# Will this change to a Trainium2 kernel pass its check?

The kernel runs 3 model parts in a row (wan, longf, mobilellm) on the 8 cores of one Trainium2 chip. It is written with Tile and Bass and kept as a source tree under src/, which a build step joins into one file. The check builds it, runs it in the instruction-level simulator with the race detector on, and compares the outputs with a reference. The source before the change passes.

## The change

~~~diff
--- a/src/schedule.py
+++ b/src/schedule.py
@@ -14,7 +14,7 @@
 from src.wan import weights as w_weights
 from src.wan.tokens import own, rows_of
 FIRST, LAST = w_plan.STAGES[0], m_plan.STAGES[-1]
-GROUPS_OF_LOADS = ("load_a", "load_c0", "load_x0", "load_x1", "load_x2", "load_b", "load_c", "load_d", "load_e", "load_f", "load_g", "load_h", "load_i", "load_j", "load_k", "load_l")
+GROUPS_OF_LOADS = ("load_a", "load_c0", *(f"load_x{i}" for i in range(4)), "load_b", "load_c", "load_d", "load_e", "load_f", "load_g", "load_h", "load_i", "load_j", "load_k", "load_l")
 def begin(kit):
     sync, act = (kit.nc.sync, kit.pid_sp), (kit.nc.scalar, kit.pid_act)
     with section(kit, "loads") as s:
@@ -23,6 +23,9 @@
         s.prefetch(1, kit.nc.scalar)
         s.prefetch(1, kit.nc.sync)
         norm.load(kit, s, 1, act, sync)
+        norm.load(kit, s, 2, act, sync)
+        mod.load_vectors(kit, s, kit.nc.sync)
+        consts.load_halves(kit, s, kit.nc.sync)
 def late_loads(kit):
     with section(kit, "late loads") as s:
         s.load("load_e", kit.sb["x_own"], own(kit.sb["x_own"], kit.ins["wan_x"], kit.pid_sp))
@@ -39,8 +42,8 @@
         w_bias.load_late(kit, s, kit.nc.sync)
     w_attention.run(kit)
     late_loads(kit)
-    mod.gates(kit)
     cross.run(kit)
+    mod.spread(kit)
     cross_output.run(kit)
     with section(kit, "longf loads") as s:
         w_bias.load_down(kit, s)
--- a/src/wan/memkv.py
+++ b/src/wan/memkv.py
@@ -2,7 +2,7 @@
 from src.wan import config as C
 from src.wan.bias import bias_row
 def feature_major(kit):
-    return kit.sb["x_half0"][:, 0, :].rearrange("p (k f) -> p k f", f=128)
+    return kit.sb["x_tile0"][:].rearrange("p (k f) -> p k f", f=128)
 def project(kit, s, name, psum):
     mem_t = feature_major(kit)
     bias_row(kit, psum, f"b_{name}")
@@ -25,7 +25,7 @@
         s.act.did(nc.scalar.activation(feature_major(kit)[:, 4 * q:4 * q + 4, :], kit.bank16(4 + q)[:, 0:512].rearrange("p (a b) -> p a b", a=4), ACT.Copy))
         s.touch(s.act, 4 + q)
     s.finish(s.pe, sb["mem"], sb["ident"])
-    s.finish(s.act, sb["x_half0"])
+    s.finish(s.act, sb["x_tile0"])
 def keys(kit, s, psum):
     nc, sb = kit.nc, kit.sb
     project(kit, s, "ck", psum)
--- a/src/wan/mod.py
+++ b/src/wan/mod.py
@@ -87,28 +87,37 @@
             s.finish(s.dve, sb["mod_b"], sb["mod_b_row"])
             s.finish(s.pe, sb["cond"], sb["ident_f"])
 def sums(kit, s):
-    nc, sb, psum = kit.nc, kit.sb, kit.bank(0)[:, 0:48]
+    nc, sb, psum, dve = kit.nc, kit.sb, kit.bank(0)[:, 0:48], s.dve
     for i in range(2):
         add_up(kit, s, sb["mod_b_rows"][:, i, :], psum[:, 24 * i:24 * i + 24])
-    s.dve.after(s.pe)
+    dve.after(s.pe)
     order = lambda x, names: x.rearrange(f"p ({names} b) -> p t i b", t=2, i=2)
-    n = s.dve.did(nc.vector.tensor_tensor(
+    dve.did(nc.vector.tensor_tensor(
         out=order(sb["mod"][:, 24:72], "t i"), in0=order(psum, "i t"), in1=order(sb["vecs"][:, 24:72], "t i"), op=ALU.add))
+    dve.after(dve)
+    n = dve.did(nc.vector.tensor_copy(sb["gate_cols"][:], sb["mod"][:, 24:36]))
+    dve.did(nc.vector.tensor_scalar(out=sb["mod"][:, 48:60], in0=sb["mod"][:, 48:60], scalar1=1.0, scalar2=None, op0=ALU.add))
     s.finish(s.pe, sb["halves"], sb["mod_b_rows"])
+    s.finish(dve, sb["mod"], sb["vecs"])
     return n
-def gates(kit):
+def gates(kit, s, ready):
+    nc, sb, (pe, act) = kit.nc, kit.sb, (s.pe, s.act)
+    pe.after(s.dve, ready)
+    for b in range(12):
+        out = kit.bank(b // 4)[:, b % 4 * 128:b % 4 * 128 + 128]
+        last = nc.tensor.matmul(out, lhsT=sb["gate_cols"][:, b:b + 1].to_broadcast([128, 128]), rhs=sb["ident"][:], start=True, stop=True)
+    act.after(pe, pe.did(last))
+    for c in range(3):
+        act.did(nc.scalar.activation(sb["gate2"][:, c * 512:c * 512 + 512], kit.bank(c), ACT.Copy))
+    n, rows = act.n, kit.bank(3)[0:12, 0:128]
+    act.after(pe, pe.did(nc.tensor.transpose(rows, sb["mod"][:, 60:72], sb["ident_f"][:])))
+    act.did(nc.scalar.activation(sb["gate_rows"][:], rows, ACT.Copy))
+    s.finish(act, sb["gate_rows"], sb["gate2"])
+    s.finish(pe, sb["mod"], sb["gate_cols"], sb["ident_f"])
+    return n
+def spread(kit):
     nc, sb = kit.nc, kit.sb
-    with section(kit, "wan gates") as s:
-        pe, dve, psum = s.pe, s.dve, kit.bank(1)[0:12, 0:256]
-        pe.after(dve, sums(kit, s))
-        for a, at in enumerate((24, 60)):
-            last = nc.tensor.transpose(psum[:, 128 * a:128 * a + 128], sb["mod"][:, at:at + 12], sb["ident_f"][:])
-        s.finish(dve, sb["gate_rows"], kit.ps[0], n=empty_rows(kit, dve, sb["gate_rows"][:], psum, (pe, pe.did(last))))
-        dve.did(nc.vector.tensor_scalar(out=sb["mod"][:, 48:60], in0=sb["mod"][:, 48:60], scalar1=1.0, scalar2=None, op0=ALU.add))
-        s.finish(dve, sb["mod"], sb["vecs"])
-        s.finish(pe, sb["mod"], sb["ident_f"])
-    line = nc.dram_tensor("wan_gates", [2, C.D], BF)
-    nc.sync.dma_start(out=line[:, :].rearrange("a (b f) -> b a f", f=128), in_=sb["gate_rows"][:])
-    for a, name in enumerate(("gate2", "gate5")):
-        nc.sync.dma_start(out=sb[name][:], in_=line[a, :].partition_broadcast(128))
+    line = nc.dram_tensor("wan_gate", [1, C.D], BF)
+    nc.sync.dma_start(out=line[0, :].rearrange("(b f) -> b f", f=128), in_=sb["gate_rows"][:])
+    nc.sync.dma_start(out=sb["gate5"][:], in_=line[0, :].partition_broadcast(128))
 
--- a/src/wan/norm.py
+++ b/src/wan/norm.py
@@ -5,20 +5,19 @@
 from src.common.warm import warm
 from src.wan import bias, config as C, mod
 from src.wan.tokens import half
-def load(kit, s, i, *queues, count=1):
-    x = kit.sb[f"x_half{i // 2}"]
+def load(kit, s, i, *queues):
+    x = kit.sb[f"x_tile{i}"]
     for j, (engine, pid) in enumerate(queues):
-        parts = half(x[:, i % 2:i % 2 + count, :], kit.ins["wan_x"], pid % 2, i, count)
-        s.load(f"load_x{i}", x, parts[j::len(queues)], engine)
+        s.load(f"load_x{i}", x, half(x[:].unsqueeze(1), kit.ins["wan_x"], pid % 2, i, 1)[j::len(queues)], engine)
 def load_rope(kit, s, engine, pid):
     for name in ("cos", "sin"):
         s.load("load_d", kit.sb[name], half(kit.sb[name], kit.ins[f"wan_{name}"], pid % 2, 0, 4), engine)
 def tile(kit, i):
-    return kit.sb[f"x_half{i // 2}"][:, i % 2, :]
+    return kit.sb[f"x_tile{i}"][:]
 class Measure:
     def __init__(self, kit, s):
         self.kit, self.s, self.roots = kit, s, {}
-        self.st = [kit.sb[f"ln_stat{i // 2}"][:, 21 * (i % 2):21 * (i % 2) + 21] for i in range(C.TILES)]
+        self.st = [kit.sb[f"ln_stat{i}"][:] for i in range(C.TILES)]
     def look(self, i):
         for c in range(3):
             stats(self.s, tile(self.kit, i), self.st[i], c, 3)
@@ -39,22 +38,20 @@
             nc.scalar.preload_act_table_set(EXP_SET)
             rows = mod.first(kit, s)
             s.sp.after(s.act, rows)
-            load(kit, s, 2, (nc.sync, kit.pid_sp), (nc.scalar, kit.pid_act), count=2)
-            mod.load_vectors(kit, s, nc.sync)
-            consts.load_halves(kit, s, nc.sync)
+            load(kit, s, 3, (nc.sync, kit.pid_sp), (nc.scalar, kit.pid_act))
             bias.load(kit, s)
             s.prefetch(2)
             for i in range(2):
                 x.root(i, x.look(i))
                 x.divide(i)
-            s.arrived(s.pe, "load_a")
             mod.vectors(kit, s)
             bias.load_gains(kit, s)
             load_rope(kit, s, nc.sync, kit.pid_sp)
             s.load("load_b", sb["mem"], [(sb["mem"][:], kit.ins["wan_mem"][:, :])])
             consts.load_pick(kit, s, nc.sync, kit.pid_sp)
-            s.finish(s.dve, sb["ln_stat0"], sb["x_half0"])
-            s.finish(s.act, sb["ln_stat0"], sb["eps6"])
+            stats = [sb[f"ln_stat{i}"] for i in range(2)]
+            s.finish(s.dve, *stats, *(sb[f"x_tile{i}"] for i in range(2)))
+            s.finish(s.act, *stats, sb["eps6"])
 class Turned:
     def __init__(self, kit, s):
         self.kit, self.s, self.turned, self.emptied, self.free = kit, s, {}, {}, {}
@@ -93,9 +90,10 @@
         self.s.pe.after(*self.emptied[b, k])
     def finish(self):
         s, sb = self.s, self.kit.sb
-        s.finish(s.pe, sb["x_half0"], sb["x_half1"], sb["ident"], sb["ident_f"], sb["halves"], sb["mod_a_rows"], sb["heat"])
-        s.finish(s.dve, sb["mod"], sb["h_t0"], sb["h_t1"], sb["x_half1"], sb["ln_stat1"])
-        s.finish(s.act, sb["mod"], sb["h_t0"], sb["h_t1"], sb["ln_stat1"], sb["eps6"])
+        stats = [sb[f"ln_stat{i}"] for i in (2, 3)]
+        s.finish(s.pe, *(sb[f"x_tile{i}"] for i in range(C.TILES)), sb["ident"], sb["ident_f"], sb["halves"], sb["mod_a_rows"], sb["heat"])
+        s.finish(s.dve, sb["mod"], sb["h_t0"], sb["h_t1"], *(sb[f"x_tile{i}"] for i in (2, 3)), *stats)
+        s.finish(s.act, sb["mod"], sb["h_t0"], sb["h_t1"], *stats, sb["eps6"])
 def rope_tables(kit, s):
     nc, sb = kit.nc, kit.sb
     for a in range(2):
--- a/src/wan/output.py
+++ b/src/wan/output.py
@@ -1,5 +1,5 @@
 from src.common.base import ACT, ALU
-from src.wan import config as C
+from src.wan import config as C, mod
 from src.wan.wide import Wide, blocks, cut, turn
 ORDER = [3 * g + h for h in range(3) for g in range(4)]
 PARTS = ((5, 0, 512), (6, 512, 512), (7, 1024, 256), (4, 1280, 256))
@@ -8,11 +8,15 @@
     return kit.sb[f"mix_all{k % 3}"][:, 2 * (k // 3):2 * (k // 3) + 2, :]
 def run(kit, s, queries):
     nc, sb, (pe, dve, act) = kit.nc, kit.sb, (s.pe, s.dve, s.act)
+    summed = mod.sums(kit, s)
+    w = Wide(kit, s, "o", PARTS, ORDER, lambda k: block(kit, k))
+    w.bias()
+    w.all(0, 2)
+    gated = mod.gates(kit, s, summed)
     s.claim(dve, sb["x1"], sb["x1_b"], sb["q2"], *(sb[f"q2_t{c}"] for c in range(3)))
     s.claim(act, *(sb[f"x1_t{c}"] for c in range(3)), sb["cq"], sb["p2"], sb["p2_t"])
-    w = Wide(kit, s, "o", PARTS, ORDER, lambda k: block(kit, k))
-    w.bias()
-    w.all(0, 8)
+    w.all(2, 8)
+    dve.after(act, gated)
     ends = [w.end(i, 8) for i in range(len(PARTS))]
     w.drop(hold=True)
     s.refill(pe, ends[0])
--- a/src/wan/plan.py
+++ b/src/wan/plan.py
@@ -6,7 +6,7 @@
     ("vec_rows", [93, 128], BF, "w_mod", "w_ln"), ("vecs", [128, 93], F32, "w_mod", "w_up"),
     ("mod_a", [128, 12], F32, "w_mod", "w_ln"), ("mod_a_row", [12, 1, 128], F32, "w_mod", "w_q"), ("mod_a_rows", [96, 1, 128], F32, "w_mod", "w_q"),
     ("mod_b", [128, 24], F32, "w_attn", "w_attn"), ("mod_b_row", [12, 2, 128], F32, "w_attn", "w_mix"), ("mod_b_rows", [96, 2, 128], F32, "w_attn", "w_o"),
-    ("gate_rows", [12, 2, 128], BF, "w_o", "w_cross"),
+    ("gate_rows", [12, 128], BF, "w_o", "w_co"), ("gate_cols", [128, 12], BF, "w_o", "w_o"),
     ("mod", [128, 72], F32, "w_mod", "w_co"),
     ("mem", [128, D], BF, "w_mod", "w_q"), 
     ("mk", [128, G], BF, "w_qkv", "w_qkv"), ("memkv", [128, 6, 128], BF, "w_qkv", "w_o"),
@@ -14,7 +14,7 @@
     ("brow", [128, D], BF, "w_attn", "w_cq"), ("brow_g", [128, 768], BF, "w_mod", "w_qkv"),
     ("g_q", [128, G], BF, "w_mod", "w_qkv"), ("g_k", [128, G], BF, "w_mod", "w_qkv"), ("g_ck", [128, G], BF, "w_mod", "w_qkv"),
     ("g_cq", [128, D], BF, "w_attn", "w_cq"),
-    ("x_half0", [128, 2, D], BF, "w_mod", "w_qkv"), ("x_half1", [128, 2, D], BF, "w_mod", "w_q"), *((f"ln_stat{j}", [128, 42], F32, "w_mod", "w_q") for j in range(2)), *((f"h_t{b}", [128, KT, 256], BF, "w_q", "w_qkv") for b in range(2)),
+    *((f"x_tile{i}", [128, D], BF, "w_mod", "w_q" if i else "w_qkv") for i in range(TILES)), *((f"ln_stat{i}", [128, 21], F32, "w_mod", "w_q") for i in range(TILES)), *((f"h_t{b}", [128, KT, 256], BF, "w_q", "w_qkv") for b in range(2)),
     ("cos", [128, TILES, 64], BF, "w_mod", "w_q"), ("sin", [128, TILES, 64], BF, "w_mod", "w_q"),
     ("cos2", [128, TILES, 64, 2], BF, "w_q", "w_qkv"), ("sin2", [128, TILES, 64, 2], BF, "w_q", "w_qkv"),
     ("raw", [128, 2, G], BF, "w_q", "w_qkv"), ("rope_a", [128, 2, G], BF, "w_q", "w_qkv"), ("rope_b", [128, 2, G], BF, "w_q", "w_qkv"),
@@ -28,7 +28,7 @@
     ("prob_wide", [128, 3, 1024], BF, "w_attn", "w_attn"), ("prob_t_wide", [128, 3, 1024], BF, "w_attn", "w_attn"),
     ("diag", [128, 3, 2, 128], BF, "w_attn", "m_attn"), ("att_stat", [128, 24], F32, "w_attn", "m_attn"),
     *((f"mix{h}", [128, 8, 64], BF, "w_attn", "w_mix") for h in range(3)), *((f"mix_all{h}", [128, 8, 64], BF, "w_attn", "w_o") for h in range(3)),
-    ("x_own", [128, D], BF, "w_attn", "w_o"), ("gate2", [128, D], BF, "w_attn", "w_o"), ("gate5", [128, D], BF, "w_attn", "l_o"),
+    ("x_own", [128, D], BF, "w_attn", "w_o"), ("gate2", [128, D], BF, "w_o", "w_o"), ("gate5", [128, D], BF, "w_co", "l_o"),
     ("x1", [128, D], F32, "w_o", "w_up"), ("b_co", [128, D], BF, "w_attn", "w_o"), ("b_down", [128, D], BF, "w_up", "w_up"), ("x1_b", [128, D], BF, "w_o", "w_o"), *((f"x1_t{c}", [128, 4, 128], BF, "w_o", "w_cq") for c in range(3)),
     ("q2", [128, D], BF, "w_o", "w_cq"), *((f"q2_t{c}", [128, 4, 128], BF, "w_o", "w_cross") for c in range(3)), ("cq", [128, 4], F32, "w_o", "w_cross"),
     ("p2", [128, H, 256], BF, "w_o", "w_cross"), ("p2_t", [128, 2 * H, 128], BF, "w_o", "w_cross"),
--- a/src/wan/qkv.py
+++ b/src/wan/qkv.py
@@ -61,15 +61,16 @@
             pe, act, dve = s.pe, s.act, s.dve
             tables = norm.rope_tables(kit, s)
             s.claim(s.pool, sb["sum_k_row"])
-            ready, seen = tiles.begin(), x.look(2)
+            x.root(2, x.look(2))
+            ready, seen = tiles.begin(), x.look(3)
             act.after(act, ready)
             for k in range(BY_ACT):
                 tiles.modulate(0, k, act)
-            x.root(2, seen)
+                if k == 2:
+                    x.root(3, seen)
             dve.after(act, ready)
             for k in range(BY_ACT, C.KT):
                 tiles.modulate(0, k, dve)
-            x.root(3, x.look(3))
             for i in (2, 3):
                 x.divide(i)
             divided = dve.n
@@ -127,7 +128,7 @@
             rotated_all(kit, s, "g_q")
             s.finish(act, sb["v_own"], sb["rstd"], sb["eps6"])
             s.finish(dve, sb["rstd"], sb["diag_k"], sb["ident"])
-            s.finish(pe, sb["x_half0"], sb["sum_k_rows"], sb["pick_k"], kit.ps[3])
+            s.finish(pe, sb["x_tile0"], sb["sum_k_rows"], sb["pick_k"], kit.ps[3])
 def diagonal(kit, s, out, column):
     return s.dve.did(kit.nc.vector.tensor_scalar(out=out, in0=kit.sb["ident"][:], scalar1=column, scalar2=None, op0=ALU.mult))
 def feature_major(kit, s, which, name, banks, diag, ready=(), free=()):
@@ -183,5 +184,5 @@
             s.touch(act, 7)
             s.finish(act, sb["memkv"], sb["eps6"], rstd)
             s.finish(dve, sb["diag_q"], sb["diag_m"], rstd)
-            s.finish(pe, sb["h_t0"], sb["h_t1"], sb["ones_sq"], sb["brow_g"], sb["x_half0"], sb["rot"], sb["sum_rows"], sb["pick"], sb["ident"], sb["mk"], sb["diag_k"], sb["diag_q"], sb["diag_m"], *kit.ps)
+            s.finish(pe, sb["h_t0"], sb["h_t1"], sb["ones_sq"], sb["brow_g"], sb["x_tile0"], sb["rot"], sb["sum_rows"], sb["pick"], sb["ident"], sb["mk"], sb["diag_k"], sb["diag_q"], sb["diag_m"], *kit.ps)
 
~~~

## Review

The diff moves mod.sums into run of src/wan/output.py, ahead of a Wide matmul, and puts the new mod.gates between the parts of that matmul. Which banks, claims and finishes does that run use?

~~~text
$ cat -n src/wan/output.py | sed -n '1,60p'
1	from src.common.base import ACT, ALU
2	from src.wan import config as C
3	from src.wan.wide import Wide, blocks, cut, turn
4	ORDER = [3 * g + h for h in range(3) for g in range(4)]
5	PARTS = ((5, 0, 512), (6, 512, 512), (7, 1024, 256), (4, 1280, 256))
6	TURNS = (3, 5, 6)
7	def block(kit, k):
8	    return kit.sb[f"mix_all{k % 3}"][:, 2 * (k // 3):2 * (k // 3) + 2, :]
9	def run(kit, s, queries):
10	    nc, sb, (pe, dve, act) = kit.nc, kit.sb, (s.pe, s.dve, s.act)
11	    s.claim(dve, sb["x1"], sb["x1_b"], sb["q2"], *(sb[f"q2_t{c}"] for c in range(3)))
12	    s.claim(act, *(sb[f"x1_t{c}"] for c in range(3)), sb["cq"], sb["p2"], sb["p2_t"])
13	    w = Wide(kit, s, "o", PARTS, ORDER, lambda k: block(kit, k))
14	    w.bias()
15	    w.all(0, 8)
16	    ends = [w.end(i, 8) for i in range(len(PARTS))]
17	    w.drop(hold=True)
18	    s.refill(pe, ends[0])
19	    ready = []
20	    for i, end in enumerate(ends):
21	        cols = w.columns(i)
22	        dve.after(pe, end)
23	        dve.did(nc.vector.tensor_tensor(out=sb["x1"][:, cols], in0=w.psum(i), in1=sb["gate2"][:, cols], op=ALU.mult))
24	        s.touch(dve, PARTS[i][0])
25	        dve.after(dve)
26	        ready.append(dve.did(nc.vector.tensor_tensor(out=sb["x1_b"][:, cols], in0=sb["x1"][:, cols], in1=sb["x_own"][:, cols], op=ALU.add)))
27	    turned = {}
28	    def turned_part(c, k, count, part, last):
29	        p = kit.bank16(TURNS[c])
30	        pe.after(dve, ready[part])
31	        n = turn(kit, s, k, sb["x1_b"], p[:, 128 * (k % 4):], count)
32	        if last:
33	            act.after(pe, n)
34	            turned[c] = act.did(nc.scalar.activation(sb[f"x1_t{c}"][:], blocks(p), ACT.Copy))
35	            s.touch(act, TURNS[c])
36	    turned_part(0, 0, 4, 0, True)
37	    queries.bias()
38	    turned_part(1, 4, 4, 1, True)
39	    pe.after(act, turned[0])
40	    queries.all(0, 2)
41	    turned_part(2, 8, 2, 2, False)
42	    turned_part(2, 10, 2, 3, True)
43	    dve.after(dve)
44	    for c in range(3):
45	        dve.did(nc.vector.tensor_tensor(out=sb["x1"][:, cut(c)], in0=sb["x1"][:, cut(c)], in1=sb["x_own"][:, cut(c)], op=ALU.add))
46	    dve.after(dve)
47	    for c in range(3):
48	        dve.did(nc.vector.tensor_tensor(out=sb["x1"][:, cut(c)], in0=sb["x1"][:, cut(c)], in1=sb["b_co"][:, cut(c)], op=ALU.add))
49	    s.finish(dve, sb["x1"], sb["x_own"], sb["gate2"], sb["b_co"])
50	    s.finish(pe, *(sb[f"mix_all{h}"] for h in range(3)), sb["x1_b"])
51	    s.finish(act, *(sb[f"x1_t{c}"] for c in range(3)))
52	    return turned
~~~

Lines 5-52 of src/wan/output.py put the Wide parts in banks 4 to 7 and claim x1, q2, p2 and others, while the diff adds no claim for gate2, gate_rows or gate_cols. Where are claim, finish, touch, after and the other section methods defined?

~~~text
$ grep -rnE 'def (claim|finish|touch|after|did|arrived|section|refill|bank|bank16|prefetch|load|begin|place|free|take)\b|^class ' src
src/wan/down.py:34:class Own:
src/wan/down.py:59:    def finish(self):
src/wan/norm.py:8:def load(kit, s, i, *queues, count=1):
src/wan/norm.py:18:class Measure:
src/wan/norm.py:58:class Turned:
src/wan/norm.py:61:    def begin(self):
src/wan/norm.py:70:    def bank(self, b, k):
src/wan/norm.py:94:    def finish(self):
src/wan/bias.py:3:def load(kit, s):
src/wan/cross.py:6:class Cross:
src/wan/mod.py:71:class Second:
src/wan/wide.py:3:class Wide:
src/mobilellm/project.py:4:class Tiles:
src/mobilellm/project.py:61:    def begin(self):
src/mobilellm/project.py:87:    def finish(self):
src/mobilellm/enter.py:6:def load(kit, s, engine):
src/mobilellm/hidden.py:6:class Hidden:
src/schedule.py:18:def begin(kit):
src/common/base.py:17:class Kit:
src/common/base.py:21:    def bank(self, b):
src/common/base.py:25:    def bank16(self, b):
src/common/arena.py:14:def place(rows, stages, base, far):
src/common/arena.py:38:class Arena:
src/common/lines.py:2:class Line:
src/common/lines.py:5:    def did(self, inst, by=1):
src/common/lines.py:9:    def after(self, line, n=None):
src/common/lines.py:11:class Section:
src/common/lines.py:17:    def finish(self, line, *tensors, n=None):
src/common/lines.py:19:    def claim(self, line, *tensors):
src/common/lines.py:21:    def touch(self, line, *banks):
src/common/lines.py:24:    def load(self, group, tensor, parts, engine=None, reads=()):
src/common/lines.py:32:    def arrived(self, line, group):
src/common/lines.py:48:    def refill(self, line=None, n=None, upto=None, pace=None):
src/common/lines.py:59:    def prefetch(self, count, engine=None):
src/common/lines.py:83:def section(kit, name):
src/common/stream.py:4:class Load:
src/common/stream.py:21:class Stream:
src/common/stream.py:46:    def free(self, upto):
src/common/attend.py:3:class Part:
src/common/attend.py:7:class Unit:
(50 lines in all)
~~~

The grep placed Section with claim, finish, touch, load and arrived in src/common/lines.py. How does a section order a first use of a tensor whose memory another tensor held, and how are banks handed over between sections?

~~~text
$ cat -n src/common/lines.py | sed -n '1,80p'
1	from contextlib import contextmanager
2	class Line:
3	    def __init__(self, engine, sem):
4	        self.engine, self.sem, self.n = engine, sem, 0
5	    def did(self, inst, by=1):
6	        inst.then_inc(self.sem, by)
7	        self.n += by
8	        return self.n
9	    def after(self, line, n=None):
10	        self.engine.wait_ge(line.sem, line.n if n is None else n)
11	class Section:
12	    def __init__(self, kit):
13	        nc, sem = kit.nc, kit.sems
14	        self.kit, self.done, self.loaded, self.read, self.groups, self.touched, self.recent = kit, {}, {}, {}, {}, {}, []
15	        self.pe, self.dve, self.act = Line(nc.tensor, sem["pe"]), Line(nc.vector, sem["dve"]), Line(nc.scalar, sem["act"])
16	        self.pool, self.sp = Line(nc.gpsimd, sem["pool"]), Line(nc.sync, sem["sp"])
17	    def finish(self, line, *tensors, n=None):
18	        self.done.setdefault((line.sem, line.n if n is None else n), []).extend(t[:] for t in tensors)
19	    def claim(self, line, *tensors):
20	        line.engine.clobber_nop([line.engine.lower_ap(t[:]) for t in tensors])
21	    def touch(self, line, *banks):
22	        for bank in banks:
23	            self.touched[line.sem, bank // 2] = line.n
24	    def load(self, group, tensor, parts, engine=None, reads=()):
25	        engine = engine or self.kit.nc.sync
26	        sem = self.kit.sems[group]
27	        entry = self.groups.setdefault(group, [sem, 0, []])
28	        for dst, src in parts:
29	            engine.dma_start(out=dst, in_=src).then_inc(sem, 16)
30	            entry[1] += 16
31	        entry[2] += [tensor, *reads]
32	    def arrived(self, line, group):
33	        line.engine.wait_ge(*self.groups[group][:2])
34	    def weights(self, name, line=None):
35	        stream = self.kit.stream
36	        slot = stream.slot(name)
37	        if slot in self.loaded:
38	            (line or self.pe).engine.wait_ge(stream.sems[slot], self.loaded[slot])
39	        return stream.get(name)
40	    def drop(self, name, line=None, n=None, hold=False):
41	        stream, line = self.kit.stream, line or self.pe
42	        self.read[stream.slot(name)] = (line, line.n if n is None else n)
43	        stream.release(name)
44	        if not hold:
45	            self.refill()
46	    def release(self, name):
47	        self.kit.stream.release(name)
48	    def refill(self, line=None, n=None, upto=None, pace=None):
49	        stream = self.kit.stream
50	        if line:
51	            self.sp.after(line, n)
52	        while (slot := stream.free(upto)) is not None:
53	            if slot in self.read:
54	                self.sp.after(*self.read[slot])
55	            if pace and len(self.recent) >= pace:
56	                self.sp.engine.wait_ge(*self.recent[-pace])
57	            self.loaded[slot] = stream.issue(self.loaded.get(slot, 0))
58	            self.recent.append((stream.sems[slot], self.loaded[slot]))
59	    def prefetch(self, count, engine=None):
60	        stream = self.kit.stream
61	        for _ in range(count):
62	            slot = stream.free(None)
63	            self.loaded[slot] = stream.issue(engine=engine)
64	    def keep(self, *names, line=None):
65	        stream, line = self.kit.stream, line or self.pe
66	        for name in names:
67	            self.read[stream.slot(name)] = (line, line.n)
68	    def close(self):
69	        stream = self.kit.stream
70	        for slot, (line, n) in self.read.items():
71	            if slot not in self.loaded:
72	                self.finish(line, stream.slots[slot], n=n)
73	        for (sem, pair), n in self.touched.items():
74	            self.done.setdefault((sem, n), []).append(self.kit.ps[pair][:])
75	        for line in (self.pe, self.dve, self.act, self.pool, self.sp):
76	            if line.n:
77	                self.done.setdefault((line.sem, line.n), [])
78	        for sem, n, tensors in self.groups.values():
79	            self.done.setdefault((sem, n), []).extend(t[:] for t in tensors)
80	        for slot, n in self.loaded.items():
~~~

The same grep placed the bank accessors in Kit and the placement in src/common/arena.py; its lines do not yet show what dtype and width a bank view has. Which shape and dtype do bank and bank16 return?

~~~text
$ cat -n src/common/base.py | sed -n '1,60p'
1	from concourse import bass, mybir
2	BF, F32, U8 = mybir.dt.bfloat16, mybir.dt.float32, mybir.dt.uint8
3	ALU, ACT, AX = mybir.AluOpType, mybir.ActivationFunctionType, mybir.AxisListType
4	PE, DVE, SCALAR, POOL, SP = (
5	    mybir.EngineType.PE, mybir.EngineType.DVE, mybir.EngineType.Activation, mybir.EngineType.Pool, mybir.EngineType.SP,
6	)
7	CORES = 8
8	GROUPS = [list(range(CORES))]
9	EXP_SET, RSQRT_SET = "natural_log_exp_and_others", "abs_reciprocal_sqrt_and_small"
10	HEADS_FROM = 2
11	SIZE = {BF: 2, F32: 4, U8: 1}
12	def nbytes(shape, dtype):
13	    n = SIZE[dtype]
14	    for d in shape[1:]:
15	        n *= d
16	    return n
17	class Kit:
18	    def __init__(self, tc, ins, outs):
19	        self.tc, self.nc, self.ins, self.outs = tc, tc.nc, ins, outs
20	        self.sb, self.stream, self.turn, self.collected = None, None, 0, 0
21	    def bank(self, b):
22	        return self.ps[b // 2][:, (b % 2) * 512:(b % 2) * 512 + 512]
23	    def pair(self, p):
24	        return self.ps[p][:, :]
25	    def bank16(self, b):
26	        return self.bank(b).bitcast(BF)
27	def head_group(pid):
28	    return (pid + 6 - HEADS_FROM) % 6
29	def ds(start, size):
30	    return bass.ds(start, size)
~~~

src/common/base.py lines 21-26 give bank b 512 columns of pair b // 2. Lines 48-80 of src/common/lines.py show touch releasing pairs with counts; the hand-over itself lies further down. What does the section entry and close do in order?

~~~text
$ cat -n src/common/lines.py | sed -n '80,130p'
80	        for slot, n in self.loaded.items():
81	            self.done.setdefault((stream.sems[slot], n), []).append(stream.slots[slot][:])
82	@contextmanager
83	def section(kit, name):
84	    s = Section(kit)
85	    with kit.tc.tile_critical(name=name, done=s.done):
86	        yield s
87	        s.close()
~~~

In src/wan/output.py the argument queries is multiplied at lines 37-40, and the diff's gates uses banks 0 to 3. Which code builds queries, calls output.run, and names PARTS or banks for them in src/wan?

~~~text
$ grep -rnE 'output\.run|Wide\(|PARTS =|queries|kit\.ps\b|add_up|empty_rows' src
src/wan/down.py:17:    s.finish(s.pe, kit.sb["hid"], kit.ps[2])
src/wan/down.py:31:                s.finish(line, sb[f"part{half}"], kit.ps[2 * half])
src/wan/tokens.py:2:PARTS = ((0, 32, 512, 1024), (32, 8, 384, 512), (40, 24, 0, 384))
src/wan/query.py:7:    return Wide(kit, s, "cq", [(c, 512 * c, 512) for c in range(3)], list(range(C.KT)), lambda k: kit.sb[f"x1_t{k // 4}"][:, k % 4, :])
src/wan/cross.py:86:        scored = query.project(kit, s, x, w, output.run(kit, s, w))
src/wan/cross.py:118:        s.finish(s.pe, sb["memkv_all"], sb["p2"], sb["p2_t"], sb["heat"], *(sb[f"q2_t{c}"] for c in range(3)), *(sb[f"cmix{c}"] for c in range(3)), *kit.ps)
src/wan/cross.py:123:    return Wide(kit, s, "co", CO, list(range(C.KT)), lambda k: kit.sb[f"cmix{k // 4}"][:, k % 4, :], opened)
src/wan/output.py:5:PARTS = ((5, 0, 512), (6, 512, 512), (7, 1024, 256), (4, 1280, 256))
src/wan/output.py:9:def run(kit, s, queries):
src/wan/output.py:13:    w = Wide(kit, s, "o", PARTS, ORDER, lambda k: block(kit, k))
src/wan/output.py:37:    queries.bias()
src/wan/output.py:40:    queries.all(0, 2)
src/wan/cross_output.py:63:            s.finish(pe, *(sb[f"cmix{c}"] for c in range(3)), sb["x2_h"], sb["ident"], sb["heat"], *kit.ps)
src/wan/mod.py:30:def empty_rows(kit, line, rows, psum, n):
src/wan/mod.py:32:def add_up(kit, s, rows, psum):
src/wan/mod.py:40:    s.finish(act, kit.ps[3])
src/wan/mod.py:48:    s.finish(s.dve, sb["vecs"], kit.ps[3])
src/wan/mod.py:56:    n = empty_rows(kit, act, sb["mod_a_row"][:], rows, (pe, turn_cols(kit, s, sb["mod_a"][:], rows)))
src/wan/mod.py:57:    s.finish(act, sb["mod_a"], sb["mod_a_row"], kit.ps[2])
src/wan/mod.py:86:            self.freed[7] = empty_rows(kit, s.dve, sb["mod_b_row"][:], self.rows, (s.pe, self.turned))
src/wan/mod.py:92:        add_up(kit, s, sb["mod_b_rows"][:, i, :], psum[:, 24 * i:24 * i + 24])
src/wan/mod.py:106:        s.finish(dve, sb["gate_rows"], kit.ps[0], n=empty_rows(kit, dve, sb["gate_rows"][:], psum, (pe, pe.did(last))))
src/wan/up.py:50:        s.finish(act, sb["hid"], sb["vecs"], *kit.ps)
src/wan/memkv.py:35:    s.finish(s.act, sb["square"], sb["ssq"], kit.ps[3])
src/wan/memkv.py:38:    s.finish(s.dve, sb["mk"], sb["g_ck"], kit.ps[3])
src/wan/qkv.py:100:def queries(kit):
src/wan/qkv.py:103:        with section(kit, "wan queries") as s:
src/wan/qkv.py:130:            s.finish(pe, sb["x_half0"], sb["sum_k_rows"], sb["pick_k"], kit.ps[3])
src/wan/qkv.py:186:            s.finish(pe, sb["h_t0"], sb["h_t1"], sb["ones_sq"], sb["brow_g"], sb["x_half0"], sb["rot"], sb["sum_rows"], sb["pick"], sb["ident"], sb["mk"], sb["diag_k"], sb["diag_q"], sb["diag_m"], *kit.ps)
src/mobilellm/down.py:28:        s.finish(s.dve, kit.ps[3], sb["m_part_oth"])
src/mobilellm/down.py:49:                s.finish(line, sb["m_part"], kit.ps[0])
src/mobilellm/output.py:49:            s.finish(dve, kit.ps[1], kit.ps[2], kit.ps[3], sb["m_x1"])
src/mobilellm/output.py:51:            s.finish(pe, sb["m_mix_a_all"], sb["m_mix_b_all"], sb["m_yo"], sb["m_x1"], sb["m_sq"], sb["m_xg"], sb["ident"], sb["ident_f"], sb["ones_sq"], *kit.ps)
src/mobilellm/up.py:42:            s.finish(dve, kit.ps[b])
src/mobilellm/up.py:50:        s.finish(act, sb["m_gate"], sb["m_sg"], sb["m_norm"], sb["l_vecs"], sb["eps6"], sb["m_xr"], kit.ps[2])
src/schedule.py:36:    qkv.queries(kit)
src/schedule.py:44:    cross_output.run(kit)
src/schedule.py:61:            ready, taken = l_output.run(kit, s)
src/schedule.py:72:    m_output.run(kit)
src/schedule.py:88:        kit.ps = kit.sb.ps
(51 lines in all)
~~~

Grep hits show queries in banks 0 to 2 (src/wan/query.py line 7) and TURNS puts the first turned part in bank 3, where gates puts its row transpose, whose copy comes after the count that gates returns. The hazards are the bank 3 overwrite, the reuse of banks 0 to 2, the unclaimed gate2 memory, and the moved loads and their waits. Does Wide add any wait on the scalar engine?

~~~text
$ cat -n src/wan/wide.py | sed -n '1,60p'
1	from src.wan import config as C
2	from src.wan.bias import bias_row
3	class Wide:
4	    def __init__(self, kit, s, name, parts, order, lhs, opened=False):
5	        self.kit, self.s, self.name, self.parts, self.order, self.lhs, self.opened, self.views = kit, s, name, parts, order, lhs, opened, {}
6	    def psum(self, i):
7	        return self.kit.bank(self.parts[i][0])[:, 0:self.parts[i][2]]
8	    def columns(self, i):
9	        return slice(self.parts[i][1], self.parts[i][1] + self.parts[i][2])
10	    def bias(self):
11	        for i, (_, first, n) in enumerate(self.parts):
12	            bias_row(self.kit, self.psum(i), f"b_{self.name}", first, n)
13	        self.opened = True
14	    def step(self, i, j):
15	        if j // 2 not in self.views:
16	            self.views[j // 2] = self.s.weights(f"w_{self.name}{j // 2}")
17	        w = self.views[j // 2][:, j % 2, self.columns(i)]
18	        return self.kit.nc.tensor.matmul(self.psum(i), lhsT=self.lhs(self.order[j]), rhs=w, start=j == 0 and not self.opened, stop=j == C.KT - 1)
19	    def all(self, lo, hi):
20	        for j in range(lo, hi):
21	            for i in range(len(self.parts)):
22	                self.step(i, j)
23	    def end(self, i, first):
24	        for j in range(first, C.KT):
25	            last = self.step(i, j)
26	        return self.s.pe.did(last)
27	    def drop(self, hold=False, first=0):
28	        for i in range(first, C.KT // 2):
29	            self.s.drop(f"w_{self.name}{i}", hold=hold)
30	def turn(kit, s, k, src, psum, count=4):
31	    for j in range(count):
32	        last = kit.nc.tensor.transpose(psum[:, j * 128:(j + 1) * 128], src[:, (k + j) * 128:(k + j + 1) * 128], kit.sb["ident"][:])
33	    return s.pe.did(last)
34	def cut(c, n=512):
35	    return slice(c * n, (c + 1) * n)
36	def blocks(psum, n=4):
37	    return psum[:, 0:128 * n].rearrange("p (a b) -> p a b", a=n)
~~~

The section lines show tile_critical closing with the done counts. Line 86 of src/wan/cross.py calls output.run as an argument of query.project. What stands on the tensor and scalar engines of that section before and after that call, and does it order bank 3?

~~~text
$ cat -n src/wan/cross.py | sed -n '66,120p'
66	        self.s.touch(dve, 2)
67	    def values(self, g):
68	        pe, dve, sb = self.s.pe, self.s.dve, self.kit.sb
69	        o = self.kit.bank((4, 6, 5)[g])
70	        pe.after(self.s.act, self.exped[min(g, 1)])
71	        pe.after(self.s.act, self.emptied[g][0])
72	        for j in range(4):
73	            h = 4 * g + j
74	            if j == 2:
75	                pe.after(dve, self.emptied[g][1])
76	            for t in range(2):
77	                last = pe.engine.matmul(o[:, j * 128:(j + 1) * 128], lhsT=sb["memkv_all"][:, 2 * (h // 3) + t, 3 + h % 3, :], rhs=sb["p2_t"][:, 2 * h + t, :], start=t == 0, stop=t == 1)
78	        dve.after(pe, pe.did(last))
79	        self.mixed[g] = dve.did(dve.engine.tensor_copy(sb[f"cmix{g}"][:], blocks(o)))
80	        self.s.touch(dve, (4, 6, 5)[g])
81	        self.s.finish(dve, sb[f"cmix{g}"])
82	def run(kit):
83	    sb = kit.sb
84	    with section(kit, "wan output and cross-attention") as s:
85	        x, w = Cross(kit, s), query.sums(kit, s)
86	        scored = query.project(kit, s, x, w, output.run(kit, s, w))
87	        co = sums(kit, s)
88	        warm(kit, s, 2, 6)
89	        x.exp(0, *x.topped[:2])
90	        ready = x.diagonals(0)
91	        x.top(2, scored)
92	        s.dve.after(s.dve)
93	        x.topped.append(x.scale(2))
94	        x.exp(1, x.topped[2])
95	        x.turn(0, ready)
96	        warm(kit, s, 5, 4)
97	        x.exp(2, x.topped[3])
98	        ready = x.diagonals(1)
99	        x.values(0)
100	        x.turn(1, ready)
101	        s.pe.after(s.dve, x.mixed[0])
102	        s.pe.after(s.act, x.exped[1])
103	        for j in range(3):
104	            co.step(0, j)
105	        ready = x.diagonals(2)
106	        x.values(1)
107	        s.pe.after(s.act, x.exped[2])
108	        co.step(0, 3)
109	        co.step(1, 0)
110	        co.step(2, 0)
111	        x.turn(2, ready)
112	        co.step(1, 1)
113	        co.step(2, 1)
114	        x.values(2)
115	        s.keep("w_co0", "w_co1")
116	        s.finish(s.dve, sb["stat"], sb["diag4"], sb["cq"])
117	        s.finish(s.act, sb["p2"], sb["p2_t"])
118	        s.finish(s.pe, sb["memkv_all"], sb["p2"], sb["p2_t"], sb["heat"], *(sb[f"q2_t{c}"] for c in range(3)), *(sb[f"cmix{c}"] for c in range(3)), *kit.ps)
119	        s.finish(s.dve, sb["p2_t"], sb["ident"], *(sb[f"q2_t{c}"] for c in range(3)))
120	CO = ((7, 0, 512), (0, 512, 512), (1, 1024, 256), (6, 1280, 256))
~~~

Moved loads remain open: the diff puts load_vectors and load_halves in the section "loads" of src/schedule.py and removes the arrival wait of load_a. Which waits and banks do first, vectors, load_vectors, add_up and empty_rows of src/wan/mod.py carry?

~~~text
$ cat -n src/wan/mod.py | sed -n '1,70p'
1	from src.common.base import ACT, ALU, BF
2	from src.common.exchange import gather
3	from src.common.lines import section
4	from src.wan import config as C
5	def load_cond(kit, s, engine):
6	    s.load("load_l", kit.sb["cond_row"], [(kit.sb["cond_row"][:], kit.ins["wan_cond"][:, :])], engine)
7	def load_vectors(kit, s, engine):
8	    sb, ins = kit.sb, kit.ins
9	    rows, blocks = sb["vec_rows"], lambda x: x.rearrange("(a b) -> a b", b=128)
10	    s.load("load_a", rows, [
11	        (rows[0:72, :], blocks(ins["wan_b_mod"][:])), (rows[72:89, :], blocks(ins["wan_b_up"][0:2176])),
12	        (rows[89:90, :], blocks(ins["wan_b_up"][2112:2240])), (rows[90:93, :], blocks(ins["wan_b_v"][:])),
13	    ], engine)
14	def partial(kit, s, names, per, blocks, psum, last_of_all=True):
15	    views = [s.weights(n) for n in names]
16	    for b in blocks:
17	        for k in range(3):
18	            w = views[k // per][:, k % per, b * 128:b * 128 + 128]
19	            last = kit.nc.tensor.matmul(psum[:, b:b + 1], lhsT=w, rhs=kit.sb["cond"][:, k:k + 1], start=k == 0, stop=k == 2)
20	    s.pe.did(last)
21	    for n in names if last_of_all else ():
22	        s.drop(n, hold=True)
23	def empty_cols(kit, line, cols, psum, n):
24	    line.after(*n)
25	    return line.did(line.engine.tensor_copy(cols, psum) if line.engine is kit.nc.vector else line.engine.activation(cols, psum, ACT.Copy))
26	def turn_cols(kit, s, cols, psum):
27	    for i in range(cols.shape[1] // 12):
28	        last = kit.nc.tensor.transpose(psum[:, 128 * i:128 * i + 128], cols[:, 12 * i:12 * i + 12], kit.sb["ident_f"][:])
29	    return s.pe.did(last)
30	def empty_rows(kit, line, rows, psum, n):
31	    return empty_cols(kit, line, rows, psum.rearrange("p (a f) -> p a f", a=rows.shape[1]), n)
32	def add_up(kit, s, rows, psum):
33	    return s.pe.did(kit.nc.tensor.matmul(psum, lhsT=rows, rhs=kit.sb["halves"][:], start=True, stop=True))
34	def condition(kit, s):
35	    nc, sb, (pe, act), cond = kit.nc, kit.sb, (s.pe, s.act), kit.bank(7)[:, 0:3]
36	    for k in range(3):
37	        last = nc.tensor.matmul(cond[:, k:k + 1], lhsT=sb["cond_row"][0:1, k * 128:k * 128 + 128], rhs=sb["ones_sq"][0:1, 0:1], start=True, stop=True)
38	    act.after(pe, pe.did(last))
39	    act.did(nc.scalar.activation(sb["cond"][:], cond, ACT.Silu))
40	    s.finish(act, kit.ps[3])
41	    s.finish(pe, sb["cond_row"], sb["ones_sq"])
42	def vectors(kit, s):
43	    nc, sb, vecs = kit.nc, kit.sb, kit.bank16(6)[:, 0:93]
44	    s.dve.after(s.pe, s.pe.did(nc.tensor.transpose(vecs, sb["vec_rows"][:, :], sb["ident"][0:93, 0:93])))
45	    s.dve.did(nc.vector.tensor_copy(sb["vecs"][:], vecs))
46	    s.dve.after(s.dve)
47	    s.dve.did(nc.vector.tensor_scalar(out=sb["vecs"][:, 12:24], in0=sb["vecs"][:, 12:24], scalar1=1.0, scalar2=None, op0=ALU.add))
48	    s.finish(s.dve, sb["vecs"], kit.ps[3])
49	    s.finish(s.pe, sb["vec_rows"], sb["ident"])
50	def first(kit, s):
51	    sb, (pe, act) = kit.sb, (s.pe, s.act)
52	    cols, rows = kit.bank(5)[:, 0:12], kit.bank(4)[0:12, 0:128]
53	    pe.after(act, 1)
54	    partial(kit, s, ["w_mod_a0", "w_mod_a1"], 2, range(12), cols)
55	    pe.after(act, empty_cols(kit, act, sb["mod_a"][:], cols, (pe, pe.n)))
56	    n = empty_rows(kit, act, sb["mod_a_row"][:], rows, (pe, turn_cols(kit, s, sb["mod_a"][:], rows)))
57	    s.finish(act, sb["mod_a"], sb["mod_a_row"], kit.ps[2])
58	    s.finish(pe, sb["cond"], sb["ident_f"])
59	    return n
60	def rows(kit, name):
61	    flat = lambda x: x[:].rearrange("p a f -> p (a f)")
62	    return flat(kit.sb[f"{name}_rows"]), flat(kit.sb[f"{name}_row"])
63	def spread_first(kit):
64	    return gather(kit, [rows(kit, "mod_a")], "R p f -> S (R p) f")
65	def apply_first(kit, s, psum):
66	    nc, sb = kit.nc, kit.sb
67	    nc.tensor.matmul(psum, lhsT=sb["mod_a_rows"][:, 0, :], rhs=sb["halves"][:], start=True, stop=False)
68	    s.act.after(s.pe, s.pe.did(nc.tensor.matmul(psum, lhsT=sb["ident_f"][:], rhs=sb["vecs"][:, 0:24], start=False, stop=True)))
69	    s.finish(s.pe, sb["vecs"])
70	    return s.act.did(nc.scalar.activation(sb["mod"][:, 0:24], psum, ACT.Copy))
~~~

The hunks of src/wan/norm.py split x_half and ln_stat into four tiles. How do look, root and divide wait for their loads and for each other, and which engines finish the tiles?

~~~text
$ cat -n src/wan/norm.py | sed -n '8,80p'
8	def load(kit, s, i, *queues, count=1):
9	    x = kit.sb[f"x_half{i // 2}"]
10	    for j, (engine, pid) in enumerate(queues):
11	        parts = half(x[:, i % 2:i % 2 + count, :], kit.ins["wan_x"], pid % 2, i, count)
12	        s.load(f"load_x{i}", x, parts[j::len(queues)], engine)
13	def load_rope(kit, s, engine, pid):
14	    for name in ("cos", "sin"):
15	        s.load("load_d", kit.sb[name], half(kit.sb[name], kit.ins[f"wan_{name}"], pid % 2, 0, 4), engine)
16	def tile(kit, i):
17	    return kit.sb[f"x_half{i // 2}"][:, i % 2, :]
18	class Measure:
19	    def __init__(self, kit, s):
20	        self.kit, self.s, self.roots = kit, s, {}
21	        self.st = [kit.sb[f"ln_stat{i // 2}"][:, 21 * (i % 2):21 * (i % 2) + 21] for i in range(C.TILES)]
22	    def look(self, i):
23	        for c in range(3):
24	            stats(self.s, tile(self.kit, i), self.st[i], c, 3)
25	        self.seen = moments(self.s, self.st[i], 3)
26	        return self.seen
27	    def root(self, i, seen):
28	        self.s.act.after(self.s.dve, seen)
29	        self.roots[i] = rsqrt(self.s, self.st[i][:, 20:21], self.st[i][:, 19:20], "eps6")
30	    def divide(self, i):
31	        self.s.dve.after(self.s.act, self.roots[i])
32	        normalize(self.s, tile(self.kit, i), tile(self.kit, i), self.st[i][:, 18:19], self.st[i][:, 20:21])
33	def measure(kit):
34	    nc, sb = kit.nc, kit.sb
35	    with mod.spread_first(kit):
36	        with section(kit, "wan modulation a, norm") as s:
37	            x = Measure(kit, s)
38	            mod.condition(kit, s)
39	            nc.scalar.preload_act_table_set(EXP_SET)
40	            rows = mod.first(kit, s)
41	            s.sp.after(s.act, rows)
42	            load(kit, s, 2, (nc.sync, kit.pid_sp), (nc.scalar, kit.pid_act), count=2)
43	            mod.load_vectors(kit, s, nc.sync)
44	            consts.load_halves(kit, s, nc.sync)
45	            bias.load(kit, s)
46	            s.prefetch(2)
47	            for i in range(2):
48	                x.root(i, x.look(i))
49	                x.divide(i)
50	            s.arrived(s.pe, "load_a")
51	            mod.vectors(kit, s)
52	            bias.load_gains(kit, s)
53	            load_rope(kit, s, nc.sync, kit.pid_sp)
54	            s.load("load_b", sb["mem"], [(sb["mem"][:], kit.ins["wan_mem"][:, :])])
55	            consts.load_pick(kit, s, nc.sync, kit.pid_sp)
56	            s.finish(s.dve, sb["ln_stat0"], sb["x_half0"])
57	            s.finish(s.act, sb["ln_stat0"], sb["eps6"])
58	class Turned:
59	    def __init__(self, kit, s):
60	        self.kit, self.s, self.turned, self.emptied, self.free = kit, s, {}, {}, {}
61	    def begin(self):
62	        kit, s = self.kit, self.s
63	        warm(kit, s, 0, 4)
64	        for a in range(2):
65	            for k in range(C.KT):
66	                self.turn(0, k, (a,))
67	        ready = mod.apply_first(kit, s, kit.bank(1)[:, 0:24])
68	        s.refill(s.act, ready, "w_o4")
69	        return ready
70	    def bank(self, b, k):
71	        return 4 + k % 4 if b else 2 + k // 2
72	    def psum(self, b, k):
73	        at = 0 if b else 256 * (k % 2)
74	        return self.kit.bank16(self.bank(b, k))[:, at:at + 256]
75	    def turn(self, b, k, tiles=range(2)):
76	        kit, pe = self.kit, self.s.pe
77	        if self.bank(b, k) in self.free:
78	            pe.after(*self.free[self.bank(b, k)])
79	        for a in tiles:
80	            last = kit.nc.tensor.transpose(self.psum(b, k)[:, a * 128:(a + 1) * 128], tile(kit, 2 * b + a)[:, k * 128:(k + 1) * 128], kit.sb["ident"][:])
~~~

Wide has no wait for the scalar engine, and line 86 of src/wan/cross.py runs output.run before query.project; measure's arrival wait for load_a goes as its loads move to an earlier section. So far bank 3 has no scalar wait past the count that gates returns. Do bias_row, query.sums or Cross's constructor add a wait?

~~~text
$ grep -rnE 'def bias_row|def sums|def project|def __init__|def load_halves|STAGES =|load_x[0-9]|"load_a"|gate_rows|gate_cols|"gate[25]"|pe\.after\(|nc\.tensor\.wait|x_half|ones_sq.*matmul|matmul.*ones_sq' src/wan
src/wan/down.py:35:    def __init__(self, kit, s, half):
src/wan/down.py:52:        dve.did(nc.vector.tensor_tensor(out=sb["x2g"][:], in0=self.banks[c], in1=sb["gate5"][:, cut], op=ALU.mult))
src/wan/down.py:61:        self.s.finish(self.s.dve, sb["x2g"], self.y0, sb["x2"], sb["gate5"])
src/wan/norm.py:9:    x = kit.sb[f"x_half{i // 2}"]
src/wan/norm.py:17:    return kit.sb[f"x_half{i // 2}"][:, i % 2, :]
src/wan/norm.py:19:    def __init__(self, kit, s):
src/wan/norm.py:50:            s.arrived(s.pe, "load_a")
src/wan/norm.py:56:            s.finish(s.dve, sb["ln_stat0"], sb["x_half0"])
src/wan/norm.py:59:    def __init__(self, kit, s):
src/wan/norm.py:78:            pe.after(*self.free[self.bank(b, k)])
src/wan/norm.py:93:        self.s.pe.after(*self.emptied[b, k])
src/wan/norm.py:96:        s.finish(s.pe, sb["x_half0"], sb["x_half1"], sb["ident"], sb["ident_f"], sb["halves"], sb["mod_a_rows"], sb["heat"])
src/wan/norm.py:97:        s.finish(s.dve, sb["mod"], sb["h_t0"], sb["h_t1"], sb["x_half1"], sb["ln_stat1"])
src/wan/bias.py:17:def bias_row(kit, psum, name, lo=0, n=384):
src/wan/bias.py:24:    kit.nc.tensor.matmul(psum, lhsT=kit.sb["ones_sq"][row:row + 1, :], rhs=rhs, start=True, stop=False)
src/wan/query.py:6:def sums(kit, s):
src/wan/query.py:8:def project(kit, s, cross, w, turned):
src/wan/query.py:13:    pe.after(act, turned[1])
src/wan/query.py:15:    pe.after(act, turned[2])
src/wan/query.py:27:        pe.after(dve, ready[c])
src/wan/query.py:29:            pe.after(act, squared[bank])
src/wan/query.py:33:        pe.after(dve, dve.did(nc.vector.tensor_copy(sb[f"q2_t{c}"][:], blocks(kit.bank16(bank)))))
src/wan/query.py:35:            pe.after(act, squared[1])
src/wan/cross.py:7:    def __init__(self, kit, s):
src/wan/cross.py:51:        pe.after(dve, ready)
src/wan/cross.py:53:            pe.after(act, self.emptied[g - 1][0])
src/wan/cross.py:54:            pe.after(dve, self.emptied[g - 1][1])
src/wan/cross.py:70:        pe.after(self.s.act, self.exped[min(g, 1)])
src/wan/cross.py:71:        pe.after(self.s.act, self.emptied[g][0])
src/wan/cross.py:75:                pe.after(dve, self.emptied[g][1])
src/wan/cross.py:101:        s.pe.after(s.dve, x.mixed[0])
src/wan/cross.py:102:        s.pe.after(s.act, x.exped[1])
src/wan/cross.py:107:        s.pe.after(s.act, x.exped[2])
src/wan/cross.py:122:def sums(kit, s, opened=False):
src/wan/output.py:23:        dve.did(nc.vector.tensor_tensor(out=sb["x1"][:, cols], in0=w.psum(i), in1=sb["gate2"][:, cols], op=ALU.mult))
src/wan/output.py:30:        pe.after(dve, ready[part])
src/wan/output.py:39:    pe.after(act, turned[0])
src/wan/output.py:49:    s.finish(dve, sb["x1"], sb["x_own"], sb["gate2"], sb["b_co"])
src/wan/cross_output.py:46:                    pe.after(dve, ready[k // 4])
src/wan/cross_output.py:50:                    pe.after(*emptied[k - 4])
(72 lines in all)
~~~

Memory placement is still open, because gate2 now starts at w_o, gate5 at w_co, and each x_half is split in two. How does place in src/common/arena.py assign offsets?

~~~text
$ cat -n src/common/arena.py | sed -n '1,75p'
1	from src.common.base import BF, F32, U8, nbytes
2	ARENA_BYTES = 206 * 1024
3	RING_SLOTS, SLOT_BYTES = 20, 6144
4	PAD = 64
5	FAR = 5
6	def round_up(n):
7	    return (n + PAD - 1) // PAD * PAD
8	def plan(rows, stages, base):
9	    for far in range(FAR, 0, -1):
10	        out = place(rows, stages, base, far)
11	        if not isinstance(out, str):
12	            return out
13	    raise AssertionError(out)
14	def place(rows, stages, base, far):
15	    at = {s: i for i, s in enumerate(stages)}
16	    size_of = lambda r: round_up(nbytes(r[1], r[2]))
17	    life = lambda r: at[r[4]] - at[r[3]] + 1
18	    todo = sorted(rows, key=lambda r: (life(r) < len(stages), -life(r) * size_of(r), r[0]))
19	    placed, out = [], {}
20	    for name, shape, dtype, first, last in todo:
21	        lo, hi, size = at[first], at[last], round_up(nbytes(shape, dtype))
22	        assert lo <= hi and name not in out, name
23	        best = None
24	        for offset in sorted({0, *(o + s for o, s, _, _ in placed), *(o - size for o, _, _, _ in placed)}):
25	            if offset < 0 or offset + size > base:
26	                continue
27	            gap = far
28	            for o, s, a, b in placed:
29	                if o < offset + size and offset < o + s:
30	                    gap = min(gap, a - hi if a > hi else lo - b)
31	            if gap > 0 and (best is None or gap > best[0]):
32	                best = (gap, offset)
33	        if not best:
34	            return f"{name}: no {size} bytes at {first}..{last}"
35	        placed.append((best[1], size, lo, hi))
36	        out[name] = (best[1], shape, dtype)
37	    return out
38	class Arena:
39	    def __init__(self, ctx, nc, rows, groups, stages):
40	        region = ctx.enter_context(nc.sbuf_tensor("arena", [128, ARENA_BYTES], U8))
41	        base = nc.lookup_mloc(region).addr
42	        self.ring = [
43	            nc.alloc_sbuf_tensor_at(f"ring{i}", [128, SLOT_BYTES // 2], BF, offset=base + i * SLOT_BYTES)
44	            for i in range(RING_SLOTS)
45	        ]
46	        at, self.of, named = RING_SLOTS * SLOT_BYTES, {}, {r[0]: r for r in rows}
47	        for group in groups:
48	            size = 0
49	            for name in group:
50	                _, shape, dtype, _, _ = named.pop(name)
51	                self.of[name] = nc.alloc_sbuf_tensor_at(name, list(shape), dtype, offset=base + at)
52	                size = max(size, round_up(nbytes(shape, dtype)))
53	            at += size
54	        for name, (offset, shape, dtype) in plan(list(named.values()), stages, ARENA_BYTES - at).items():
55	            self.of[name] = nc.alloc_sbuf_tensor_at(name, list(shape), dtype, offset=base + at + offset)
56	        self.ps = [ctx.enter_context(nc.psum_tensor(f"ps{i}", [128, 1024], F32)) for i in range(4)]
57	    def __getitem__(self, name):
58	        return self.of[name]
~~~

The greps showed bias_row and query.project only in part: bias_row issues a matmul at src/wan/bias.py line 24, and the body of Cross's constructor was not read; query.sums only builds a Wide. Arena placement picks offsets by stage, so a fit was not worked out. Bank 3 is a hazard that the printed lines decide. Does the check report an unordered access there?

## Verdict

1. The change puts sums and gates into output.run, inside the section at src/wan/cross.py lines 84-86. Before, a separate section computed the gates, in banks 0 and 1.
2. In gates the scalar engine copies banks 0 to 2 into gate2, and n = act.n is taken. The lines after that issue the tensor engine's transpose of mod[:, 60:72] into bank 3 and a fourth activation, which copies those rows to gate_rows. The returned count n covers three copies, not the fourth.
3. dve.after(act, gated) therefore covers banks 0 to 2. Queries reuse these (src/wan/query.py line 7) after turned_part(0), which waits for ready[0] of the vector engine. They are closed.
4. TURNS[0] is 3 (src/wan/output.py line 6). turned_part(0) transposes x1_b into bank16(3), bytes 0 to 1023 (4 blocks x 128 columns x 2 bytes). The fourth activation reads bytes 0 to 511 (128 x 4) on rows 0 to 11. In turned_part the tensor engine waits for ready[0], a count of the vector engine; Wide has no scalar wait (src/wan/wide.py lines 10-26). Its first scalar wait in output.run after that is line 39, after the overwrite. Nothing orders read and overwrite.
5. Bank 0 is read by the vector engine before the count that gates waits for: closed.
6. Open: the arena fit, the late claims, unclaimed gate2, and waits for loads now in the section "loads". Each likely holds.
7. Step 4 weighs most: likely a data race.

Forecast: data race.

## The check

~~~text
tile_stack_wan_longf_mobilellm.py: 49 modules, 2718 lines
E   concourse.bass_interp.WorkerRaceCondition: Worker process crashed during simulation: 1 (exit code 1), 2 (exit code 1), 3 (exit code 1), 4 (exit code 1), 5 (exit code 1), 6 (exit code 1), 7 (exit code 1), 8 (exit code 1)
E   Worker 1 raised bass_rust.PsumBankConflict: PSUM bank conflict (core 0): PE WRITE(ps1) and the earlier Activation READ(ps1) both use PSUM bank 3, partitions 0-31, and nothing orders them: the earlier instruction is Activation instruction #92 and engine PE is only synchronized with Activation instructions through #91. Two engines may not access one 2048-byte PSUM bank within the same 32-partition quadrant at the same time, reads included and whether or not their bytes overlap (here partitions 0-11 on Activation and 0-127 on PE): the bank is one single-ported RAM per partition and the hardware does not arbitrate. On trn2 the NEFF runs to completion and NRT reports TRAINIUM_NC_ERROR_TYPE_PSUM_COLLISION (NRT_EXEC_COMPLETED_WITH_ERR, code 1004), a colliding read can return corrupted data and a colliding Activation or DVE write is mostly dropped; measured for every pairing of a PE write, an Activation read or write and a DVE read or write in one block, clean across quadrants and across banks. Order the two with a semaphore wait, or put them on different banks. (neuron-cc's scheduler fe
E   Prior Instruction I-2364 : ACT Activation wait:S[pe]>=125 out=[dt.bfloat16@timed_kernel/gate_rows_280_set:[[128, 12], [1, 128]]] in=[dt.float32@ps1_set+512:[[1024, 12], [1, 128]], 0, 1, 0] func=ActivationFunctionType.Copy  update:S[act]++1 layer=timed_kernel
E   Current Instruction I-2446 :  PE Matmult wait:S[dve]>=156 out=[dt.bfloat16@ps1_set+1024:[[2048, 128], [1, 128]]] in=[dt.bfloat16@timed_kernel/ident_142_set:[[128, 128], [1, 128]], dt.bfloat16@timed_kernel/x1_b_235_set:[[1536, 128], [1, 128]]] start_tensor_calc=True stop_tensor_calc=True is_transpose=True tile_size=(128, 128) tile_position=(0, 0)  layer=timed_kernel
E   Prior READ AP: PhysicalAccessPattern(ap=[[1024, 12], [1, 128]], offset=512, dtype=dt.float32, dynamic_ap_info=None, memref='ps1', memsetref='ps1_set', shape_register=None, bass_ap=None)
E   Current WRITE AP: PhysicalAccessPattern(ap=[[2048, 128], [1, 128]], offset=1024, dtype=dt.bfloat16, dynamic_ap_info=None, memref='ps1', memsetref='ps1_set', shape_register=None, bass_ap=None)
E   Prior Instruction Traceback:
E     File "test_sim_stack_wan_longf_mobilellm.py", line 1161, in test_tile_stack_wan_longf_mobilellm
E       _rtest()
E     File "test_sim_stack_wan_longf_mobilellm.py", line 867, in test_tile_stack_wan_longf_mobilellm
E       _ret = tile_stack_wan_longf_mobilellm_kernel(tc, ins, outs)
E     File "src/main.py:7, in tile_stack_wan_longf_mobilellm_kernel
E       schedule__run(tc, ins, outs)
E     File "src/schedule.py:97, in schedule__run
E       schedule__wan_layer(kit, y0)
E     File "src/schedule.py:45, in schedule__wan_layer
E       wan_cross__run(kit)
E     File "src/wan/cross.py:86, in wan_cross__run
E       scored = wan_query__project(kit, s, x, w, wan_output__run(kit, s, w))
E     File "src/wan/output.py:15, in wan_output__run
E       gated = wan_mod__gates(kit, s, summed)
E     File "src/wan/mod.py:114, in wan_mod__gates
E       act.did(nc.scalar.activation(sb["gate_rows"][:], rows, common_base__ACT.Copy))
E   Current Instruction Traceback:
E     File "test_sim_stack_wan_longf_mobilellm.py", line 1161, in test_tile_stack_wan_longf_mobilellm
E       _rtest()
E     File "test_sim_stack_wan_longf_mobilellm.py", line 867, in test_tile_stack_wan_longf_mobilellm
E       _ret = tile_stack_wan_longf_mobilellm_kernel(tc, ins, outs)
E     File "src/main.py:7, in tile_stack_wan_longf_mobilellm_kernel
E       schedule__run(tc, ins, outs)
E     File "src/schedule.py:97, in schedule__run
E       schedule__wan_layer(kit, y0)
E     File "src/schedule.py:45, in schedule__wan_layer
E       wan_cross__run(kit)
E     File "src/wan/cross.py:86, in wan_cross__run
E       scored = wan_query__project(kit, s, x, w, wan_output__run(kit, s, w))
E     File "src/wan/output.py:40, in wan_output__run
E       turned_part(0, 0, 4, 0, True)
E     File "src/wan/output.py:35, in turned_part
E       n = wan_wide__turn(kit, s, k, sb["x1_b"], p[:, 128 * (k % 4):], count)
E     File "src/wan/wide.py:32, in wan_wide__turn
E       last = kit.nc.tensor.transpose(psum[:, j * 128:(j + 1) * 128], src[:, (k + j) * 128:(k + j + 1) * 128], kit.sb["ident"][:])
E   (The other workers' errors are in this exception's `raised`, and on stderr.)
1 failed
~~~

## Finding the cause

The check answered that the bank 3 accesses are unordered: Activation instruction 92 reads while the tensor engine is synchronized through 91. The tracebacks name src/wan/mod.py line 114 and src/wan/output.py line 40. Does returning the count of the fourth copy close the conflict, and does anything else appear later in the run?

The message names PSUM bank 3 on core 0: the Activation read into gate_rows (src/wan/mod.py line 114) and the tensor engine's transpose from turned_part(0, 0, 4, 0, True) (src/wan/output.py line 40) are unordered. In gates the change takes n = act.n after the copies of banks 0 to 2 and returns it; the fourth activation raises the count by one more. Of the scalar engine's counts, the vector engine waits for the returned one, and the tensor engine learns of the scalar engine through the vector engine's ready[0]. It is thus synchronized through instruction 91, while the gate_rows copy is 92. TURNS[0] is bank 3, so the transpose may start while that copy reads. The line that sets it off is the one that assigns n from act.n before the last copy.

~~~diff
--- a/src/wan/mod.py
+++ b/src/wan/mod.py
@@ -109,9 +109,9 @@
     act.after(pe, pe.did(last))
     for c in range(3):
         act.did(nc.scalar.activation(sb["gate2"][:, c * 512:c * 512 + 512], kit.bank(c), ACT.Copy))
-    n, rows = act.n, kit.bank(3)[0:12, 0:128]
+    rows = kit.bank(3)[0:12, 0:128]
     act.after(pe, pe.did(nc.tensor.transpose(rows, sb["mod"][:, 60:72], sb["ident_f"][:])))
-    act.did(nc.scalar.activation(sb["gate_rows"][:], rows, ACT.Copy))
+    n = act.did(nc.scalar.activation(sb["gate_rows"][:], rows, ACT.Copy))
     s.finish(act, sb["gate_rows"], sb["gate2"])
     s.finish(pe, sb["mod"], sb["gate_cols"], sb["ident_f"])
     return n
~~~

The bank 3 conflict likely disappears, since ready[0] then follows all four scalar copies. No new cycle is likely, because the fourth copy needs a transpose issued before w.all(2, 8). The check likely passes, with the parts left open in the review still to be shown by the run.

~~~text
tile_stack_wan_longf_mobilellm.py: 49 modules, 2718 lines
Relative error of output 0 in the simulator: 2.555e-03
Relative error of output 1 in the simulator: 5.175e-03
Relative error of output 2 in the simulator: 6.220e-03
1 passed
~~~

The fix was run again with one part left out at a time (lines of the changed kernel):
- src/wan/mod.py:112: not needed, the check passes without it.
- src/wan/mod.py:114: needed, the last part left.

What is left of the fix, which passes:

~~~diff
--- a/src/wan/mod.py
+++ b/src/wan/mod.py
@@ -111,7 +111,7 @@
         act.did(nc.scalar.activation(sb["gate2"][:, c * 512:c * 512 + 512], kit.bank(c), ACT.Copy))
     n, rows = act.n, kit.bank(3)[0:12, 0:128]
     act.after(pe, pe.did(nc.tensor.transpose(rows, sb["mod"][:, 60:72], sb["ident_f"][:])))
-    act.did(nc.scalar.activation(sb["gate_rows"][:], rows, ACT.Copy))
+    n = act.did(nc.scalar.activation(sb["gate_rows"][:], rows, ACT.Copy))
     s.finish(act, sb["gate_rows"], sb["gate2"])
     s.finish(pe, sb["mod"], sb["gate_cols"], sb["ident_f"])
     return n
~~~

## Why

In gates (src/wan/mod.py) the changed kernel took n = act.n after the scalar copies of banks 0 to 2, then copied the bank 3 rows into gate_rows and returned the earlier n. The vector engine waited for that n before computing ready[0], and the tensor engine waited for ready[0] before turned_part(0) in src/wan/output.py transposed x1_b into bank 3. The check reported a PsumBankConflict: the read was Activation instruction 92, PE was synchronized through 91. With n taken from the gate_rows copy, and nothing else changed, the check passed.

The bank 3 transpose failed when the scalar count behind ready[0] stopped one short of the gate_rows read; it held when that count included the read and, before the change, when gates had its rows in bank 1, in its own section.

Read before the verdict: src/wan/output.py:1-60, src/common/lines.py:1-80, src/common/base.py:1-60, src/common/lines.py:80-130, src/wan/wide.py:1-60, src/wan/cross.py:66-120, src/wan/mod.py:1-70, src/wan/norm.py:8-80, src/common/arena.py:1-75.
